# Will this change to a Trainium2 kernel pass its check?

The kernel runs 3 model parts in a row (unet, mamba780, pythia1b) on the 8 cores of one Trainium2 chip. It is written with Tile and Bass and kept as a source tree under src/, which a build step joins into one file. The check builds it, runs it in the instruction-level simulator with the race detector on, and compares the outputs with a reference. The source before the change passes.

## The change

~~~diff
--- a/src/common/vectors.py
+++ b/src/common/vectors.py
@@ -10,13 +10,13 @@
     ("dtc", "const", 4576, (96, 5), F32),
     ("vm", "const", 4608, (128, 19), F32),
     ("vp", "const", 4704, (128, 80), F32),
-    ("vrow_t", "w_pythia", 36864, (4, 512), BF),
-    ("vrow_p", "w_pythia", 38144, (80, 128), BF),
-    ("vrow_g", "w_pythia", 38400, (3, 128), BF),
-    ("vrow_h", "w_pythia", 38656, (6, 128), BF),
-    ("dtsrc", "w_pythia", 38912, (3, 6), BF),
-    ("dtrow", "w_pythia", 38944, (3, 96), BF),
-    ("headsel", "w_pythia", 39168, (6, 3, 128), F32),
+    ("vrow_t", "w_pythia", 65536, (4, 512), BF),
+    ("vrow_p", "w_pythia", 66560, (80, 128), BF),
+    ("vrow_g", "w_pythia", 66816, (3, 128), BF),
+    ("vrow_h", "w_pythia", 67072, (6, 128), BF),
+    ("dtsrc", "w_pythia", 67328, (3, 6), BF),
+    ("dtrow", "w_pythia", 67360, (3, 96), BF),
+    ("headsel", "w_pythia", 67584, (6, 3, 128), F32),
 ]
 UNET = ("g_r1", "b_r1", "b_c1c", "time", "g_r2", "b_r2", "b_c2c", "g_at", "b_at", "b_o")
 HEAD = dict(bq_own=0, bk_own=1, bv_own=2, bq_sh=3, bk_sh=4, bv_sh=5)
--- a/src/loads.py
+++ b/src/loads.py
@@ -36,15 +36,15 @@
                + [(s.wdb, s.wdb[:, 0:10, 96:128], rows(low[0:1280], 10)), (s.wdb, s.wdb[:, 10:12, 96:128], rows(low[1280:1536], 2))])
 def scores(k):
     s, i = k.s, k.i
-    return 10, repeated(s.wz, i["mamba780_w_z"][:, :], [(0, 5), (5, 10)])
+    return 8, (repeated(s.wz, i["mamba780_w_z"][:, :], [(0, 5), (5, 10)]) + by_chunk(s.pk, i["pythia1b_w_k"][:, :], 2) + by_chunk(s.pv, i["pythia1b_w_v"][:, :], 2))
 def keys(k):
-    return 13, cache(k.s.kn, k.i["pythia1b_k_past"])
+    return 15, cache(k.s.kn, k.i["pythia1b_k_past"])
+def proj(k):
+    return 2, by_chunk(k.s.po, k.i["pythia1b_w_o"][:, :], 2)
 def project(k):
-    return 7, by_chunk(k.s.wmo, k.i["mamba780_w_o"][:, :], 3) + by_chunk(k.s.pup, k.i["pythia1b_w_up"][:, :], 8)
+    return 4, by_chunk(k.s.wmo, k.i["mamba780_w_o"][:, :], 3) + by_chunk(k.s.pup, k.i["pythia1b_w_up"][:, :], 8)
 def tail(k):
-    return 2, by_chunk(k.s.pk, k.i["pythia1b_w_k"][:, :], 2)
-def tail_out(k):
-    return 4, by_chunk(k.s.pv, k.i["pythia1b_w_v"][:, :], 2)
-def norm(k):
-    return 6, cache(k.s.val, k.i["pythia1b_v_past"]) + by_chunk(k.s.po, k.i["pythia1b_w_o"][:, :], 2) + by_chunk(k.s.pdown, k.i["pythia1b_w_down"][:, :], 8)
+    return 15, cache(k.s.val, k.i["pythia1b_v_past"])
+def mix(k):
+    return 2, by_chunk(k.s.pdown, k.i["pythia1b_w_down"][:, :], 8)
 
--- a/src/mamba/output.py
+++ b/src/mamba/output.py
@@ -1,14 +1,13 @@
-from src.common import exchange, stream
+from src.common import exchange
 from src.common.types import OP, X
 from src.mamba.config import EPS, OUT, TAIL
 INNER = 3072
-def tail(k, loads):
+def tail(k):
     nc, s = k.nc, k.s
     with exchange.opened(k, [s.mg24all[:], s.ss24all[:]], 2) as cc:
         exchange.gather(k, cc, [(s.mg24all[:], s.mg24[:].rearrange("p n t -> p (n t)"), "R p f -> S p R f", None), (s.ss24all[:], s.ss24[:], "R p f -> S (R p) f", None)])
     done = {(k.pe, 2): [s.mg24all[:], s.ss24all[:], s.onesf[:], s.wmo[:]], (k.dve, 2): [s.y1t[:], s.r24[:], s.xres24[:], *k.whole(6, 7)], (k.pool, 1): [s.r24[:], s.mhalf[:]]}
     with k.tc.tile_critical(name="mamba_tail_out", done=done):
-        stream.issue(k, done, loads, [(k.pe, 1)])
         for c in range(24):
             m = nc.tensor.matmul(k.bank(6, TAIL, OUT), lhsT=s.mg24all[:, c // 3, TAIL * (c % 3) : TAIL * (c % 3) + TAIL], rhs=s.wmo[:, c, :], start=c == 0, stop=c == 23)
         m.then_inc(k.pe, 1)
@@ -19,29 +18,27 @@
         nc.gpsimd.tensor_tensor(s.r24[:, 1:2], s.r24[:, 0:1], s.mhalf[0:TAIL], OP.pow).then_inc(k.pool, 1)
         nc.vector.wait_ge(k.pool, 1)
         nc.vector.scalar_tensor_tensor(s.y1t[:], k.bank(6, TAIL, OUT), s.r24[:, 1:2], s.xres24[:], OP.mult, OP.add).then_inc(k.dve, 1)
-def everything(k):
+def scales(k):
     nc, s = k.nc, k.s
-    v = nc.vector
-    rows = [k.y1d[128 * tt : 128 * tt + 128, :] for tt in range(3)]
+    done = {(k.pool, 1): [s.r2[:], s.mhalf[:]], (k.dve, 2): [s.ssall[:], s.r2[:]]}
+    with k.tc.tile_critical(name="mamba_scales", done=done):
+        nc.vector.reduce_sum(s.r2[:, 0:3], s.ssall[:].rearrange("p r f -> p (r f)").rearrange("p (q t) -> p t q", t=3), axis=X).then_inc(k.dve, 1)
+        nc.vector.wait_ge(k.dve, 1)
+        nc.vector.tensor_scalar(s.r2[:, 0:3], s.r2[:, 0:3], 1.0 / INNER, EPS, OP.mult, OP.add).then_inc(k.dve, 1)
+        nc.gpsimd.wait_ge(k.dve, 2)
+        nc.gpsimd.tensor_tensor(s.r2[:, 3:6], s.r2[:, 0:3], s.mhalf[:].broadcast_to([128, 3]), OP.pow).then_inc(k.pool, 1)
+def block(k, tt):
+    nc, s = k.nc, k.s
+    rows, y = k.y1d[128 * tt : 128 * tt + 128, :], getattr(s, f"y1_{tt}")
     x = [s.mgall0, s.mgall1, s.mgall2]
-    with exchange.opened(k, rows, 3) as cc:
-        done = {(k.pe, 3): [*(m[:] for m in x), s.wmo[:]], (k.pool, 1): [s.r2[:], s.mhalf[:]], (k.dve, 5): [s.ssall[:], s.r2[:], s.xres[:], *k.whole(0, 2, 4)]}
-        for tt in range(3):
-            done[(k.dve, 3 + tt)] = done.get((k.dve, 3 + tt), []) + [getattr(s, f"y1_{tt}")[:]]
-        with k.tc.tile_critical(name="mamba_out", done=done):
-            v.reduce_sum(s.r2[:, 0:3], s.ssall[:].rearrange("p r f -> p (r f)").rearrange("p (q t) -> p t q", t=3), axis=X).then_inc(k.dve, 1)
-            v.wait_ge(k.dve, 1)
-            v.tensor_scalar(s.r2[:, 0:3], s.r2[:, 0:3], 1.0 / INNER, EPS, OP.mult, OP.add).then_inc(k.dve, 1)
-            nc.gpsimd.wait_ge(k.dve, 2)
-            nc.gpsimd.tensor_tensor(s.r2[:, 3:6], s.r2[:, 0:3], s.mhalf[:].broadcast_to([128, 3]), OP.pow).then_inc(k.pool, 1)
-            v.wait_ge(k.pool, 1)
-            for tt in range(3):
-                for c in range(24):
-                    m = nc.tensor.matmul(k.bank(2 * tt, 128, OUT), lhsT=x[c % 3][:, c // 3, 128 * tt : 128 * tt + 128], rhs=s.wmo[:, c, :], start=c == 0, stop=c == 23)
-                m.then_inc(k.pe, 1)
-                v.wait_ge(k.pe, tt + 1)
-                v.scalar_tensor_tensor(getattr(s, f"y1_{tt}")[:], k.bank(2 * tt, 128, OUT), s.r2[:, 3 + tt : 4 + tt], s.xres[:, tt, :], OP.mult, OP.add).then_inc(k.dve, 1)
-        exchange.gather(k, cc, [(rows[tt], getattr(s, f"y1_{tt}")[:], "R p c -> S p (R c)", None) for tt in range(3)])
-    for tt in range(3):
-        nc.sync.dma_start(out=k.o[1][128 * tt : 128 * tt + 128, :], in_=rows[tt])
+    with exchange.opened(k, [rows], 1) as cc:
+        done = {(k.pe, 1): [*(m[:] for m in x), s.wmo[:]], (k.dve, 1): [y[:], s.r2[:], s.xres[:], *k.whole(2 * (tt % 2))]}
+        with k.tc.tile_critical(name=f"mamba_out{tt}", done=done):
+            for c in range(24):
+                m = nc.tensor.matmul(k.bank(2 * (tt % 2), 128, OUT), lhsT=x[c % 3][:, c // 3, 128 * tt : 128 * tt + 128], rhs=s.wmo[:, c, :], start=c == 0, stop=c == 23)
+            m.then_inc(k.pe, 1)
+            nc.vector.wait_ge(k.pe, 1)
+            nc.vector.scalar_tensor_tensor(y[:], k.bank(2 * (tt % 2), 128, OUT), s.r2[:, 3 + tt : 4 + tt], s.xres[:, tt, :], OP.mult, OP.add).then_inc(k.dve, 1)
+        exchange.gather(k, cc, [(rows, y[:], "R p c -> S p (R c)", None)])
+    nc.sync.dma_start(out=k.o[1][128 * tt : 128 * tt + 128, :], in_=rows)
 
--- a/src/mamba/ssd.py
+++ b/src/mamba/ssd.py
@@ -1,4 +1,4 @@
-from src.common import exchange
+from src.common import exchange, stream
 from src.common.types import FN, OP
 from src.common.vectors import G_O
 from src.mamba.config import HEADS, PAIRS, T
@@ -60,7 +60,7 @@
     mm(0), mm(1), mm(2), tile(0), mm(3), mm(4), tile(1), mm(5), tile(2)
     v.wait_ge(k.pe, SS[2])
     v.tensor_copy(s.ssrow[:], k.bank(6, 128, 9)).then_inc(k.dve, 1)
-def mix(k):
+def mix(k, loads):
     s = k.s
     dst = [s.mgall0, s.mgall1, s.mgall2, s.ssall]
     src = [s.mloc0, s.mloc1, s.mloc2, s.ssrow]
@@ -71,6 +71,7 @@
         for n in range(3):
             done[(k.dve, W[n] + 2)] = [src[n][:]]
         with k.tc.tile_critical(name="mamba_mix", done=done):
+            stream.issue(k, done, loads)
             tensor_engine(k)
             scalar_engine(k)
             vector_engine(k)
--- a/src/pythia/intake.py
+++ b/src/pythia/intake.py
@@ -1,5 +1,5 @@
 import concourse.bass as bass
-from src.common import exchange, stream
+from src.common import exchange
 from src.common.types import OP
 from src.common.vectors import COLS
 from src.common.warm import busy
@@ -9,13 +9,12 @@
     dst = s.yg[:, 0:1536].rearrange("b (r f) -> b r f", r=8)
     with exchange.opened(k, [dst], 1) as cc:
         exchange.gather(k, cc, [(dst, s.y1t[:], "R p f -> S p R f", None)])
-def norm(k, loads):
+def norm(k):
     nc, s = k.nc, k.s
     v = nc.vector
     used = [s.yg[:], s.lst[:], s.lmv[:], s.pn[:], s.hwa[:], s.hwm[:], s.vp[:]]
     done = {(k.pe, 1): [s.pn[:], s.ident[:], s.ones[:], *k.whole(6)], (k.dve, 10): [s.ha[:]], (k.dve, 14): [s.hm[:], *used, *k.whole(5)], (k.pool, 1): [s.lmv[:], s.mhalf[:]]}
     with k.tc.tile_critical(name="pythia_norm", done=done):
-        stream.issue(k, done, loads, [(k.dve, 1)])
         for c in range(3):
             v.bn_stats(s.lst[:, c, :], s.yg[:, 512 * c : 512 * c + 512]).then_inc(k.dve, 1)
         v.wait_ge(k.dve, 1)
@@ -28,7 +27,7 @@
         nc.gpsimd.tensor_tensor(s.lmv[:, 3:4], s.lmv[:, 2:3], s.mhalf[0:B], OP.pow).then_inc(k.pool, 1)
         v.wait_ge(k.pool, 1)
         v.tensor_scalar(s.pn[:], s.yg[:, 0:1536], s.lmv[:, 0:1], s.lmv[:, 3:4], OP.subtract, OP.mult).then_inc(k.dve, 1)
-        busy(k, 16, 6)
+        busy(k, 4, 6)
         nc.tensor.wait_ge(k.dve, 7)
         for c in range(12):
             m = nc.tensor.matmul(k.bank(5, 128, B, B * c), lhsT=s.pn[:, 128 * c : 128 * c + 128], rhs=s.ident[0:B, 0:B], start=True, stop=True)
--- a/src/schedule.py
+++ b/src/schedule.py
@@ -26,7 +26,7 @@
     steps.prepare(k)
     vectors.turn_pythia(k)
     m_in.prepare(k)
-    proj.output(k)
+    proj.output(k, loads.proj(k))
     m_pr.taps(k)
     cache.turn_keys(k, 0, 6, (6, 7))
 def mamba(k):
@@ -35,19 +35,22 @@
     m_in.local_moves(k)
     m_tail.tail(k, loads.tail(k))
     gates.gate(k, 0)
-    m_out.tail(k, loads.tail_out(k))
+    m_out.tail(k)
     p_in.receive(k)
-    cache.turn_keys(k, 6, 12, (6, 7))
     gates.gate(k, 1)
+def pythia(k):
+    p_in.norm(k)
     gates.gate(k, 2)
     gates.grams(k)
-def pythia(k):
-    p_in.norm(k, loads.norm(k))
-    k.nc.sync.dma_start(out=k.o[0][:, :], in_=k.y0d[:, 0:1280])
-    ssd.mix(k)
+    cache.turn_keys(k, 6, 12, (6, 7))
+    ssd.mix(k, loads.mix(k))
     heads.heads(k)
     p_in.residual(k)
-    m_out.everything(k)
     p_out.down(k)
+    m_out.scales(k)
+    m_out.block(k, 0)
     p_out.finish(k)
+    m_out.block(k, 1)
+    m_out.block(k, 2)
+    k.nc.sync.dma_start(out=k.o[0][:, :], in_=k.y0d[:, 0:1280])
 
--- a/src/unet/attention.py
+++ b/src/unet/attention.py
@@ -51,9 +51,9 @@
         for tt in range(NT[h]):
             m = t.matmul(k.bank(BANKP[h], 64, 128, 128 * tt), lhsT=hd.tok[h][:, tt, :], rhs=s.ident[:], start=True, stop=True)
         m.then_inc(k.pe, 1)
-    values(0), values(1), first("s", 0, 0), first("s", 1, 0), first(0, 0, 1), turn("s"), first(0, 1, 2)
-    second("s", 0, 2), second("s", 1, 2), second("s", 2, 2), first(0, 2, 3), first(0, 3, 4), second("s", 3, 3), values(2)
-    first(1, 0, 5), first(1, 1, 6), turn(0), values(3)
+    values(0), values(1), busy(k, 8, 5), first("s", 0, 0), first("s", 1, 0), busy(k, 2, 5), first(0, 0, 1), busy(k, 2, 5)
+    turn("s"), first(0, 1, 2), busy(k, 2, 5), second("s", 0, 2), second("s", 1, 2), second("s", 2, 2), first(0, 2, 3), busy(k, 2, 6)
+    first(0, 3, 4), second("s", 3, 3), values(2), first(1, 0, 5), busy(k, 2, 6), first(1, 1, 6), busy(k, 1, 6), turn(0), values(3)
     second(0, 0, 7), second(0, 1, 7), second(0, 2, 7), mix("s"), first(1, 2, 7), second(0, 3, 9), first(1, 3, 8), back("s")
     mix(0), busy(k, 3, 6), turn(1), second(1, 0, 14), second(1, 1, 14), second(1, 2, 14), back(0), second(1, 3, 15), busy(k, 2, 6), mix(1), busy(k, 3, 6), back(1), busy(k, 6, 6)
 def scalar_engine(k, hd):
--- a/src/unet/proj.py
+++ b/src/unet/proj.py
@@ -1,9 +1,9 @@
-from src.common import exchange
+from src.common import exchange, stream
 from src.common.types import OP
 from src.common.vectors import UNET
 from src.common.warm import busy
 from src.unet.config import T
-def output(k):
+def output(k, loads):
     nc, s = k.nc, k.s
     t, v, a = nc.tensor, nc.vector, nc.scalar
     steps = [(s.wos[:, i, :], s.mixs_all[:].rearrange("p r f -> p (r f)")[:, i * T : i * T + T]) for i in range(4)]
@@ -13,6 +13,7 @@
         done = {(k.pe, 2): [s.wos[:], s.wo0[:], s.wo1[:], s.mixs_all[:], s.mix0_all[:], s.mix1_all[:]], (k.pe, 5): [s.qsel[:], s.pb[:], s.ident[:], s.ones[:], *k.whole(6)],
                 (k.dve, 1): [s.y0a[:]], (k.dve, 2): [s.y0b[:], s.x1a[:], s.x1b[:], s.uvec[:], *k.whole(0, 2)], (k.act, 3): [s.y0tok[:], s.pb[:], *k.whole(2, 4, 5)]}
         with k.tc.tile_critical(name="unet_proj", done=done):
+            stream.issue(k, done, loads, [(k.pe, 1)])
             for lo, hi in ((0, 4), (4, 12), (12, 20)):
                 if lo == 12:
                     busy(k, 12, 6)
~~~

## Review

The diff moves seven tiles of src/common/vectors.py in region w_pythia from offsets 36864 to 39168 up to 65536 to 67584, and loads pk, pv and po earlier. The question for this search, taken from the region name in that hunk, is which other tiles are placed in w_pythia, at which offsets, and how the region itself is placed.

~~~text
$ grep -rnE 'w_pythia|\("(pk|pv|po|pup|pdown|wz|wmo|kn|val)"' src
src/mamba/plan.py:3:    ("wz", "w_mamba", 0, (128, 12, 384), BF),
src/mamba/plan.py:4:    ("wmo", "w_mamba", 9216, (128, 24, 192), BF),
src/pythia/plan.py:3:    ("pdown", "w_unet", 0, (128, 8, 2048), BF),
src/pythia/plan.py:4:    ("pq", "w_pythia", 0, (128, 16, 256), BF),
src/pythia/plan.py:5:    ("pk", "w_pythia", 8192, (128, 16, 256), BF),
src/pythia/plan.py:6:    ("pv", "w_pythia", 16384, (128, 16, 256), BF),
src/pythia/plan.py:7:    ("pup", "w_pythia", 24576, (128, 16, 1024), BF),
src/pythia/plan.py:8:    ("kn", "w_unet", 18432, (128, 24, 256), BF),
src/pythia/plan.py:9:    ("po", "w_pythia", 57344, (128, 2, 2048), BF),
src/pythia/plan.py:10:    ("kt", "w_pythia", 65536, (128, 2, 24, 128), BF),
src/pythia/plan.py:11:    ("val", "w_mamba", 18432, (128, 24, 256), BF),
src/pythia/plan.py:33:    ("up", "w_pythia", 0, (128, 8, 24), F32),
src/pythia/plan.py:34:    ("part", "w_pythia", 768, (128, 384), F32),
src/pythia/plan.py:35:    ("parts8", "w_pythia", 2304, (128, 8, 48), F32),
src/pythia/plan.py:36:    ("fsum", "w_pythia", 3840, (128, 48), F32),
src/pythia/plan.py:37:    ("xb", "w_pythia", 4064, (24, 256), F32),
src/pythia/plan.py:38:    ("bsl", "w_pythia", 5088, (24, 2, 256), BF),
src/pythia/plan.py:39:    ("xsl", "w_pythia", 6112, (24, 256), BF),
src/pythia/plan.py:40:    ("res", "w_pythia", 6624, (24, 256), BF),
src/pythia/plan.py:41:    ("out2", "w_pythia", 8192, (24, 2048), BF),
src/common/arena.py:7:    "w_pythia": (70816, 77824),
src/common/vectors.py:13:    ("vrow_t", "w_pythia", 36864, (4, 512), BF),
src/common/vectors.py:14:    ("vrow_p", "w_pythia", 38144, (80, 128), BF),
src/common/vectors.py:15:    ("vrow_g", "w_pythia", 38400, (3, 128), BF),
src/common/vectors.py:16:    ("vrow_h", "w_pythia", 38656, (6, 128), BF),
src/common/vectors.py:17:    ("dtsrc", "w_pythia", 38912, (3, 6), BF),
src/common/vectors.py:18:    ("dtrow", "w_pythia", 38944, (3, 96), BF),
src/common/vectors.py:19:    ("headsel", "w_pythia", 39168, (6, 3, 128), F32),
~~~

The list shows kt at 65536 with (128, 2, 24, 128) BF, which is 12288 bytes up to 77824, so the seven moved tiles now lie inside kt; before they lay inside pup. The question, from those tile names, is which lines read or write headsel, dtsrc, dtrow, the vrow tiles and kt, and where turn_keys and turn_pythia stand.

~~~text
$ grep -rnE 'headsel|dtsrc|dtrow|vrow_|s\.kt\b|turn_keys|turn_pythia|\.kn\b|VROWS|vrow' src
src/pythia/cache.py:1:def turn_keys(k, first, last, banks):
src/pythia/cache.py:4:    done = {(k.pe, n): [s.kn[:], s.ident[:]], (k.act, n - n // 2): [s.kt[:], *k.whole(banks[0])], (k.dve, n // 2): [s.kt[:], *k.whole(banks[1])]}
src/pythia/cache.py:11:                m = nc.tensor.matmul(k.bank(banks[i % 2], 128, 128, 128 * q), lhsT=s.kn[:, 2 * g + q // 2, 128 * (q % 2) : 128 * (q % 2) + 128], rhs=s.ident[:], start=True, stop=True)
src/pythia/cache.py:16:                nc.vector.tensor_copy(s.kt[:, :, 2 * g : 2 * g + 2, :], src).then_inc(k.dve, 1)
src/pythia/cache.py:19:                nc.scalar.copy(s.kt[:, :, 2 * g : 2 * g + 2, :], src).then_inc(k.act, 1)
src/pythia/heads.py:29:            m = t.matmul(k.bank(5, 128, 1, b), lhsT=s.kt[:, e, b, :], rhs=s.qb[:, e, b : b + 1], start=e == 0, stop=e == 1)
src/pythia/heads.py:87:            (k.pe, 9): [s.pswap[:], s.identf[:], s.ones[:], s.onesf[:], s.kt[:], s.val[:], *inner, *k.whole(5)],
src/schedule.py:27:    vectors.turn_pythia(k)
src/schedule.py:31:    cache.turn_keys(k, 0, 6, (6, 7))
src/schedule.py:40:    cache.turn_keys(k, 6, 12, (6, 7))
src/common/consts.py:39:    g.memset(s.vrow_h[:], 0.0)
src/common/consts.py:66:    g.memset(s.headsel[:], 0.0)
src/common/consts.py:67:    by_half = s.headsel[:].rearrange("h a (b e) -> h a b e", b=2)
src/common/consts.py:69:    g.memset(s.dtrow[:], 0.0)
src/common/consts.py:73:    g.memset(s.vrow_p[:], 0.0)
src/common/consts.py:74:    g.memset(s.vrow_t[:, 384:512], 0.0)
src/common/vectors.py:3:    ("vrow_u", "const", 3712, (10, 160), BF),
src/common/vectors.py:13:    ("vrow_t", "w_pythia", 36864, (4, 512), BF),
src/common/vectors.py:14:    ("vrow_p", "w_pythia", 38144, (80, 128), BF),
src/common/vectors.py:15:    ("vrow_g", "w_pythia", 38400, (3, 128), BF),
src/common/vectors.py:16:    ("vrow_h", "w_pythia", 38656, (6, 128), BF),
src/common/vectors.py:17:    ("dtsrc", "w_pythia", 38912, (3, 6), BF),
src/common/vectors.py:18:    ("dtrow", "w_pythia", 38944, (3, 96), BF),
src/common/vectors.py:19:    ("headsel", "w_pythia", 39168, (6, 3, 128), F32),
src/common/vectors.py:29:    return [(0, k.s.vrow_u, [(k.s.vrow_u[n : n + 1, :], src[:, :] if len(src.shape) == 2 else src[:].unsqueeze(0)) for n, src in enumerate(srcs)])]
src/common/vectors.py:34:            m = k.nc.tensor.matmul(k.bank(6, 128, 10, 16 * n)[32 * q : 32 * q + 32], lhsT=s.vrow_u[:, 4 if n else q : 160 : 5], rhs=s.ident[0:10, 0:10], start=True, stop=True)
src/common/vectors.py:40:            (2, s.vrow_h, [(s.vrow_h[n : n + 1, :], k.own(src, 128).unsqueeze(0)) for n, src in enumerate(srcs)]
src/common/vectors.py:41:             + [(s.vrow_h[n + 3 : n + 4, 0:64], k.shared(src).unsqueeze(0)) for n, src in enumerate(srcs)])]
src/common/vectors.py:43:    k.nc.tensor.matmul(k.bank(6, 128, 6), lhsT=k.s.vrow_h[:], rhs=k.s.ident[0:6, 0:6], start=True, stop=True)
src/common/vectors.py:48:    return [(3, s.vrow_t, [(s.vrow_t[:, 0:384], k.own(taps, 384)), (s.vrow_t[:, 480:512], taps[:, k.low()])]),
src/common/vectors.py:49:            (4, s.vrow_g, [(s.vrow_g[:], i["mamba780_g_o"][:].rearrange("(r c) -> r c", c=128))]),
src/common/vectors.py:50:            (5, s.dtsrc, [(s.dtsrc[n : n + 1, :], i["mamba780_" + name][:].unsqueeze(0)) for n, name in enumerate(("dt_bias", "a_log", "skip"))]),
src/common/vectors.py:56:        t.matmul(k.bank(6, 128, 4, 4 * n), lhsT=s.vrow_t[:, 128 * n : 128 * n + 128], rhs=s.ident[0:4, 0:4], start=True, stop=True)
src/common/vectors.py:57:    t.matmul(k.bank(6, 128, 3, G_O), lhsT=s.vrow_g[:], rhs=s.ident[0:3, 0:3], start=True, stop=True)
src/common/vectors.py:60:    nc.vector.tensor_copy(s.dtrow[:].rearrange("r (a b) -> r a b", a=3)[:, :, 0:6], s.dtsrc[:].unsqueeze(1).broadcast_to([3, 3, 6]))
src/common/vectors.py:61:    t.matmul(k.bank(6, 96, 3, 32), lhsT=s.dtrow[:], rhs=s.ident[0:3, 0:3], start=True, stop=True)
src/common/vectors.py:64:        t.matmul(k.bank(6, 128, 1, 40 + a), lhsT=s.headsel[:, a, :], rhs=s.dtc[0:6, 2:3], start=True, stop=True)
src/common/vectors.py:69:    return [(7, s.vrow_p, [(s.vrow_p[r : r + n, :], src[:].rearrange("(r c) -> r c", c=128)) for (r, n), src in rows]
src/common/vectors.py:70:             + [(s.vrow_p[COLS[n][0] : COLS[n][0] + 1, 0:32], i["pythia1b_" + n][:, :]) for n in ("cos", "sin")])]
src/common/vectors.py:71:def turn_pythia(k):
(46 lines in all)
~~~

The region w_pythia is named in src/common/arena.py line 7 with the pair 70816 and 77824, and no printed line so far shows how one tile that overlays another is opened or ordered. The question for src/common/arena.py is how tiles of one region that share bytes are created, and whether a later tile waits for the release of an earlier one.

~~~text
$ cat -n src/common/arena.py | sed -n '1,75p'
1	from types import SimpleNamespace
2	from src.common.types import BF, F32, P
3	TOTAL = 212480
4	ZONES = {
5	    "w_unet": (0, 34560),
6	    "w_mamba": (34560, 36256),
7	    "w_pythia": (70816, 77824),
8	    "late": (148640, 12288),
9	    "const": (160928, 10752),
10	    "act": (171680, 40800),
11	}
12	SIZE = {BF: 2, F32: 4}
13	def width(shape, dtype):
14	    n = SIZE[dtype]
15	    for d in shape[1:]:
16	        n *= d
17	    return n
18	def place(nc, plans):
19	    nc.alloc_sbuf_tensor("slab_head", [P, 8], F32)
20	    base = nc.sbuf_base + (-nc.sbuf_base) % 128
21	    nc.alloc_sbuf_tensor("slab", [P, (TOTAL + 128) // 4], F32)
22	    s = SimpleNamespace()
23	    for name, zone, offset, shape, dtype in (row for plan in plans for row in plan):
24	        start, size = ZONES[zone]
25	        assert offset % 32 == 0 and offset + width(shape, dtype) <= size, (name, offset, width(shape, dtype), size)
26	        setattr(s, name, nc.alloc_sbuf_tensor_at(name, list(shape), dtype, offset=base + start + offset))
27	    return s
28	def banks(nc):
29	    out = []
30	    for b in (0, 2):
31	        pair = nc.alloc_psum_tensor(f"bank{b}", [P, 1024], F32)
32	        out += [(pair, 0), (pair, 512)]
33	    return out + [(nc.alloc_psum_tensor(f"bank{b}", [P, 512], F32), 0) for b in range(4, 8)]
~~~

The arena places every tile by fixed address, so kt at 65536 to 77824 and the moved tiles truly share bytes, and no slot wait is set there. The question for src/schedule.py, from the hunks there, is the full program order of the vector turns, turn_keys, gates, norm, mix, and the loads passed to each.

~~~text
$ cat -n src/schedule.py | sed -n '1,60p'
1	from src import loads
2	from src.common import consts, stream, vectors
3	from src.mamba import gates, intake as m_in, output as m_out, project as m_pr, ssd, steps, tail as m_tail
4	from src.pythia import cache, heads, intake as p_in, output as p_out
5	from src.unet import attention as u_at, conv, intake as u_in, proj, qkv as u_qkv
6	def run(k):
7	    with k.tc.manual_schedule():
8	        unet(k)
9	        mamba(k)
10	        pythia(k)
11	def unet(k):
12	    stream.start(k, loads.start(k), vectors.residues(k), loads.first(k))
13	    consts.first(k)
14	    consts.second(k)
15	    k.read_index()
16	    stream.vectors(k, "unet_biases", vectors.heads(k), loads.second(k))
17	    u_in.intake(k)
18	    conv.first(k, loads.conv0(k), consts.third)
19	    stream.vectors(k, "mamba_vectors", vectors.mamba(k))
20	    vectors.turn_heads(k)
21	    conv.second(k, loads.conv1(k))
22	    stream.vectors(k, "pythia_vectors", vectors.pythia(k))
23	    u_qkv.project(k, loads.qkv(k))
24	    u_at.attend(k, loads.scores(k), loads.keys(k))
25	    vectors.turn_mamba(k)
26	    steps.prepare(k)
27	    vectors.turn_pythia(k)
28	    m_in.prepare(k)
29	    proj.output(k)
30	    m_pr.taps(k)
31	    cache.turn_keys(k, 0, 6, (6, 7))
32	def mamba(k):
33	    proj.send_rows(k)
34	    m_pr.project(k, loads.project(k))
35	    m_in.local_moves(k)
36	    m_tail.tail(k, loads.tail(k))
37	    gates.gate(k, 0)
38	    m_out.tail(k, loads.tail_out(k))
39	    p_in.receive(k)
40	    cache.turn_keys(k, 6, 12, (6, 7))
41	    gates.gate(k, 1)
42	    gates.gate(k, 2)
43	    gates.grams(k)
44	def pythia(k):
45	    p_in.norm(k, loads.norm(k))
46	    k.nc.sync.dma_start(out=k.o[0][:, :], in_=k.y0d[:, 0:1280])
47	    ssd.mix(k)
48	    heads.heads(k)
49	    p_in.residual(k)
50	    m_out.everything(k)
51	    p_out.down(k)
52	    p_out.finish(k)
~~~

The hunks in src/mamba/ssd.py, src/unet/proj.py and src/pythia/intake.py add or drop stream.issue, once without a wait list. The question is how stream.issue is defined in src/common/stream.py: which engine queue it uses, what its wait list does, and what a load without one waits for.

~~~text
$ grep -rnE . src/common/stream.py
1:SLOTS = 16
2:DEPTH = 3
3:def issue(k, done, loads, gate=()):
4:    first, units = loads
5:    for sem, value in gate:
6:        k.nc.sync.wait_ge(sem, value)
7:    for n, (tensor, dst, src) in enumerate(units):
8:        if n >= DEPTH:
9:            k.nc.sync.wait_ge(k.ring[(first + n - DEPTH) % SLOTS], 16)
10:        k.nc.sync.dma_start(out=dst, in_=src).then_inc(k.ring[(first + n) % SLOTS], 16)
11:        done[(k.ring[(first + n) % SLOTS], 16)] = [tensor[:]]
12:def together(k, done, slot, tensor, parts, queue):
13:    for dst, src in parts:
14:        queue.dma_start(out=dst, in_=src).then_inc(k.small[slot], 16)
15:    done[(k.small[slot], 16 * len(parts))] = [tensor[:]]
16:def vectors(k, name, loads, more=(0, [])):
17:    done = {}
18:    with k.tc.tile_critical(name=name, done=done):
19:        issue(k, done, more)
20:        for slot, tensor, parts in loads:
21:            together(k, done, slot, tensor, parts, k.nc.sync)
22:def start(k, x, first, weights):
23:    done = {}
24:    with k.tc.tile_critical(name="first_loads", done=done):
25:        issue(k, done, x)
26:        for slot, tensor, parts in first:
27:            together(k, done, slot, tensor, parts, k.nc.scalar)
28:        issue(k, done, weights, [(k.small[slot], 16 * len(parts))])
~~~

The arena shows fixed addresses only; val at 18432 in w_mamba, kn at 18432 and pdown at 0 in w_unet were listed earlier, and the diff moves the loads of val and pdown. The question is which other tiles the plan in src/mamba/plan.py places beside val, wz and wmo, with each offset and zone.

~~~text
$ grep -rnE '\("[a-z0-9_]+", "' src/mamba/plan.py
3:    ("wz", "w_mamba", 0, (128, 12, 384), BF),
4:    ("wmo", "w_mamba", 9216, (128, 24, 192), BF),
5:    ("wu", "w_mamba", 18432, (128, 12, 384), BF),
6:    ("wdt", "w_mamba", 33024, (128, 12, 6), BF),
7:    ("wdb", "w_mamba", 33184, (128, 12, 128), BF),
9:    ("mgall0", "late", 0, (128, 8, 384), BF),
10:    ("mgall1", "late", 6144, (128, 8, 384), BF),
11:    ("mgall2", "w_mamba", 0, (128, 8, 384), BF),
12:    ("xg", "act", 0, (128, 12, 384), BF),
13:    ("sel5", "w_unet", 15616, (26, 5, 128), BF),
14:    ("act3", "act", 10752, (128, 3, 384), BF),
15:    ("bcall", "w_unet", 4096, (32, 8, 384), BF),
16:    ("gate", "act", 14592, (128, 3, 384), BF),
17:    ("rbc", "act", 16896, (128, 384), F32),
18:    ("parts", "act", 18432, (96, 384), BF),
19:    ("vdt", "act", 19200, (128, 3, 384), BF),
20:    ("gt", "act", 21504, (128, 768), BF),
22:    ("xres", "act", 25344, (128, 3, 192), BF),
24:    ("u", "act", 27648, (128, 3, 400), BF),
25:    ("ub", "act", 30048, (128, 400), BF),
26:    ("bcl", "act", 30848, (32, 384), BF),
27:    ("sq", "act", 31648, (128, 4, 384), BF),
28:    ("dtv", "act", 34720, (96, 384), F32),
29:    ("run", "act", 36256, (96, 384), F32),
30:    ("rem", "act", 37792, (96, 384), F32),
31:    ("hi", "act", 39328, (96, 384), BF),
32:    ("rt", "act", 40096, (128, 8), F32),
33:    ("dtt", "act", 40128, (128, 3, 6), F32),
34:    ("pexp", "act", 40224, (96, 6, 24), BF),
35:    ("gate24", "act", 40512, (128, 3, 24), F32),
36:    ("xres24", "late", 10240, (24, 192), BF),
37:    ("ones96", "late", 10624, (96, 384), F32),
38:    ("g24", "act", 27648, (128, 3, 24), BF),
39:    ("ex24", "act", 27808, (128, 3, 6, 24), BF),
40:    ("m24", "act", 28672, (128, 3, 6, 24), BF),
41:    ("w24", "act", 29536, (128, 3, 24), F32),
42:    ("q24", "act", 29824, (128, 3, 24), BF),
43:    ("mg24", "act", 29984, (128, 3, 24), BF),
44:    ("ss24", "act", 30144, (1, 24), F32),
45:    ("mg24all", "act", 30240, (128, 8, 72), BF),
(50 lines in all)
~~~

The changed schedule puts norm before gate 2 and grams, and the plan puts bcall (4096) and sel5 (15616) in w_unet, where pdown spans 0 to 32768 and kn begins at 18432. From the moved gates calls, the question for src/mamba/gates.py is which tiles and PSUM banks gate and grams read, and under which done entries they are released.

~~~text
$ cat -n src/mamba/gates.py | sed -n '1,60p'
1	from src.common.types import FN
2	from src.mamba.config import CHUNKS, ORDER, PAIRS, T
3	def gate(k, n):
4	    nc, s = k.nc, k.s
5	    done = {(k.pe, 1): [s.wz[:], s.xg[:]], (k.dve, 1): [s.rbc[:], *k.whole(2)], (k.act, 1): [s.gate[:], s.wtmp[:]]}
6	    with k.tc.tile_critical(name=f"mamba_gate{n}", done=done):
7	        for i, c in enumerate(ORDER):
8	            m = nc.tensor.matmul(k.bank(2 + n % 2, 128, T), lhsT=s.wz[:, c, 128 * n : 128 * n + 128], rhs=s.xg[:, c, :], start=i == 0, stop=i == CHUNKS - 1)
9	        m.then_inc(k.pe, 1)
10	        nc.vector.wait_ge(k.pe, 1)
11	        nc.vector.tensor_mul(s.wtmp[:], k.bank(2 + n % 2, 128, T), s.rbc[:]).then_inc(k.dve, 1)
12	        nc.scalar.wait_ge(k.dve, 1)
13	        nc.scalar.activation(s.gate[:, n, :], s.wtmp[:], FN.Silu).then_inc(k.act, 1)
14	def grams(k):
15	    nc, s = k.nc, k.s
16	    with k.tc.tile_critical(name="mamba_grams", done={(k.pe, 1): [s.bcall[:]], (k.act, 1): [s.gt[:], *k.whole(0)]}):
17	        for b, at, n in PAIRS:
18	            for q in range(4):
19	                m = nc.tensor.matmul(k.bank(0, 128, n, at), lhsT=s.bcall[:, q, 128 * b : 128 * b + 128], rhs=s.bcall[:, 4 + q, T - n : T], start=q == 0, stop=q == 3)
20	        m.then_inc(k.pe, 1)
21	        nc.scalar.wait_ge(k.pe, 1)
22	        nc.scalar.copy(s.gt[:], k.bank(0, 128, 768)).then_inc(k.act, 1)
~~~

Gate n reads wz, xg and rbc and writes wtmp and gate; grams reads bcall on the tensor engine and lists it at pe 1, line 16. pdown, now loaded in mamba_mix, covers bcall and kn. The question for src/mamba/ssd.py, from its hunk, is whether mix itself reads bcall or another w_unet tile, and what its done list and semaphores hold.

~~~text
$ cat -n src/mamba/ssd.py | sed -n '1,80p'
1	from src.common import exchange
2	from src.common.types import FN, OP
3	from src.common.vectors import G_O
4	from src.mamba.config import HEADS, PAIRS, T
5	D, Y, SS = (1, 2, 4, 6, 9, 11), (3, 5, 7, 10, 12, 14), (8, 13, 15)
6	E, SQ = (1, 2, 3, 5, 6, 8), (4, 7, 9)
7	MM, W = (1, 2, 3, 7, 8, 12), (4, 9, 13)
8	def tensor_engine(k):
9	    s, t = k.s, k.nc.tensor
10	    def d(h):
11	        if h >= 2:
12	            t.wait_ge(k.act, E[h - 2])
13	        for b, at, n in PAIRS:
14	            out = k.bank(2 * (h % 2), 128, n, at)
15	            t.matmul(out, lhsT=s.sel[:, h, :], rhs=s.parts[:, T - n : T], start=True, stop=False)
16	            t.matmul(out, lhsT=s.parts[:, 128 * b : 128 * b + 128], rhs=s.nsel[:, h : h + 1].broadcast_to([96, n]), start=False, stop=False)
17	            m = t.matmul(k.bank(2 * (h % 2), 128, 128, at), lhsT=s.ident[:], rhs=s.negmask[:], start=False, stop=True)
18	        m.then_inc(k.pe, 1)
19	    def y(h):
20	        t.wait_ge(k.dve, MM[h])
21	        for i, (b, at, n) in enumerate(sorted(PAIRS)):
22	            m = t.matmul(k.bank(4 + h // 2 % 2, 128, n, T - n)[64 * (h % 2) : 64 * (h % 2) + 64], lhsT=s.vdt[:, b, 64 * h : 64 * h + 64], rhs=s.mm[:, h % 2, at : at + n],
23	                         start=i == 0, stop=i == 2)
24	        m.then_inc(k.pe, 1)
25	    def ss(a):
26	        t.wait_ge(k.act, SQ[a])
27	        for tt in range(3):
28	            m = t.matmul(k.bank(6, 128, 1, 3 * a + tt), lhsT=s.msq[:, 128 * tt : 128 * tt + 128], rhs=s.ones[:, 0:1], start=True, stop=True)
29	        m.then_inc(k.pe, 1)
30	    d(0), d(1), y(0), d(2), y(1), d(3), y(2), ss(0), d(4), y(3), d(5), y(4), ss(1), y(5), ss(2)
31	def scalar_engine(k):
32	    s, a = k.s, k.nc.scalar
33	    def exp(h):
34	        a.wait_ge(k.pe, D[h])
35	        if h >= 2:
36	            a.wait_ge(k.dve, MM[h - 2])
37	        a.activation(s.dx[:, h % 2, :], k.bank(2 * (h % 2), 128, 768), FN.Exp).then_inc(k.act, 1)
38	    def square(n):
39	        a.wait_ge(k.dve, W[n] + 1)
40	        if n:
41	            a.wait_ge(k.pe, SS[n - 1])
42	        a.activation(s.msq[:], s.wtmp[:], FN.Square).then_inc(k.act, 1)
43	    exp(0), exp(1), exp(2), square(0), exp(3), exp(4), square(1), exp(5), square(2)
44	def vector_engine(k):
45	    s, v = k.s, k.nc.vector
46	    def mm(h):
47	        v.wait_ge(k.act, E[h])
48	        if h >= 2:
49	            v.wait_ge(k.pe, Y[h - 2])
50	        v.tensor_mul(s.mm[:, h % 2, :], s.dx[:, h % 2, :], s.gt[:]).then_inc(k.dve, 1)
51	    def tile(n):
52	        v.wait_ge(k.pe, Y[2 * n + 1])
53	        if n:
54	            v.wait_ge(k.act, SQ[n - 1])
55	        v.scalar_tensor_tensor(s.wtmp[:], s.act3[:, n, :], s.skipv[:, n : n + 1], k.bank(4 + n % 2, 128, T), OP.mult, OP.add).then_inc(k.dve, 1)
56	        v.wait_ge(k.dve, W[n])
57	        v.tensor_mul(s.wtmp[:], s.wtmp[:], s.gate[:, n, :]).then_inc(k.dve, 1)
58	        v.wait_ge(k.dve, W[n] + 1)
59	        v.tensor_scalar(getattr(s, f"mloc{n}")[:], s.wtmp[:], s.vm[:, G_O + n : G_O + n + 1], None, OP.mult).then_inc(k.dve, 1)
60	    mm(0), mm(1), mm(2), tile(0), mm(3), mm(4), tile(1), mm(5), tile(2)
61	    v.wait_ge(k.pe, SS[2])
62	    v.tensor_copy(s.ssrow[:], k.bank(6, 128, 9)).then_inc(k.dve, 1)
63	def mix(k):
64	    s = k.s
65	    dst = [s.mgall0, s.mgall1, s.mgall2, s.ssall]
66	    src = [s.mloc0, s.mloc1, s.mloc2, s.ssrow]
67	    with exchange.opened(k, [d[:] for d in dst], 4) as cc:
68	        inner = [s.dx[:], s.mm[:], s.wtmp[:], s.msq[:]]
69	        done = {(k.pe, 15): [*inner, s.sel[:], s.nsel[:], s.parts[:], s.ident[:], s.negmask[:], s.vdt[:], s.ones[:]], (k.act, 9): [*inner, *k.whole(0, 2)],
70	                (k.dve, 16): [*inner, s.gt[:], s.act3[:], s.skipv[:], s.gate[:], s.vm[:], s.ssrow[:], *k.whole(4, 5, 6)]}
71	        for n in range(3):
72	            done[(k.dve, W[n] + 2)] = [src[n][:]]
73	        with k.tc.tile_critical(name="mamba_mix", done=done):
74	            tensor_engine(k)
75	            scalar_engine(k)
76	            vector_engine(k)
77	        exchange.gather(k, cc, [(d[:], x[:], "R p f -> S p R f", None) for d, x in zip(dst, src)])
~~~

The lines showed mix reading sel, nsel, parts, vdt, act3, gate and gt and writing dx, mm, wtmp, msq and the mloc tiles, with no bcall; the zones of several are not shown yet. From ssd.py lines 68 to 70, the diff and src/pythia/intake.py in it, the question is where these, the norm tiles and other w_unet tiles lie.

~~~text
$ grep -rnE '\("[a-z0-9_]+", "w_unet"|"(dx|mm|msq|mloc[0-9]*|sel|nsel|negmask|y1_[0-9]|y1t|wtmp|ssrow|ssall|r2|r24|yg|lst|lmv|pn|hwa|hwm|ha|hm|qb|y0a|y0b|y0tok|mixs_all|mix0_all|mix1_all)", "|f"(mloc|y1_)' src
src/mamba/output.py:30:            done[(k.dve, 3 + tt)] = done.get((k.dve, 3 + tt), []) + [getattr(s, f"y1_{tt}")[:]]
src/mamba/output.py:43:                v.scalar_tensor_tensor(getattr(s, f"y1_{tt}")[:], k.bank(2 * tt, 128, OUT), s.r2[:, 3 + tt : 4 + tt], s.xres[:, tt, :], OP.mult, OP.add).then_inc(k.dve, 1)
src/mamba/output.py:44:        exchange.gather(k, cc, [(rows[tt], getattr(s, f"y1_{tt}")[:], "R p c -> S p (R c)", None) for tt in range(3)])
src/mamba/plan.py:13:    ("sel5", "w_unet", 15616, (26, 5, 128), BF),
src/mamba/plan.py:15:    ("bcall", "w_unet", 4096, (32, 8, 384), BF),
src/mamba/plan.py:21:    *[(f"mloc{n}", "act", 23040 + 768 * n, (128, 384), BF) for n in range(3)],
src/mamba/plan.py:23:    *[(f"y1_{n}", "act", 26496 + 384 * n, (128, 192), BF) for n in range(3)],
src/mamba/plan.py:47:    ("y1t", "act", 31488, (24, 192), BF),
src/mamba/plan.py:48:    ("r24", "act", 31872, (24, 2), F32),
src/mamba/plan.py:49:    ("dx", "act", 27648, (128, 2, 768), BF),
src/mamba/plan.py:50:    ("mm", "act", 30720, (128, 2, 768), BF),
src/mamba/plan.py:51:    ("wtmp", "act", 33792, (128, 384), F32),
src/mamba/plan.py:52:    ("msq", "act", 35328, (128, 384), BF),
src/mamba/plan.py:53:    ("ssrow", "act", 36096, (128, 9), F32),
src/mamba/plan.py:54:    ("ssall", "const", 9504, (128, 8, 9), F32),
src/mamba/plan.py:55:    ("r2", "act", 36160, (128, 6), F32),
src/mamba/ssd.py:59:        v.tensor_scalar(getattr(s, f"mloc{n}")[:], s.wtmp[:], s.vm[:, G_O + n : G_O + n + 1], None, OP.mult).then_inc(k.dve, 1)
src/pythia/plan.py:3:    ("pdown", "w_unet", 0, (128, 8, 2048), BF),
src/pythia/plan.py:8:    ("kn", "w_unet", 18432, (128, 24, 256), BF),
src/pythia/plan.py:12:    ("yg", "const", 5184, (24, 2048), BF),
src/pythia/plan.py:13:    ("lst", "const", 9280, (24, 4, 6), F32),
src/pythia/plan.py:14:    ("lmv", "const", 9376, (24, 4), F32),
src/pythia/plan.py:15:    ("hwa", "w_mamba", 33184, (128, 16, 24), F32),
src/pythia/plan.py:16:    ("ha", "w_mamba", 34720, (128, 16, 24), BF),
src/pythia/plan.py:17:    ("hwm", "w_unet", 32768, (128, 16, 24), F32),
src/pythia/plan.py:18:    ("pn", "act", 36288, (24, 1536), BF),
src/pythia/plan.py:19:    ("hm", "act", 39360, (128, 16, 24), BF),
src/pythia/plan.py:21:    ("qb", "w_mamba", 31296, (128, 2, 24), BF),
src/common/consts.py:11:    ("negmask", "const", 1376, (128, 128), BF),
src/common/consts.py:12:    ("sel", "const", 1632, (96, 6, 128), BF),
src/common/consts.py:13:    ("nsel", "const", 3168, (96, 6), BF),
src/unet/plan.py:3:    ("wc1", "w_unet", 0, (128, 3, 10, 160), BF),
src/unet/plan.py:4:    ("wc2", "w_unet", 9600, (128, 3, 10, 160), BF),
src/unet/plan.py:5:    ("wqkv", "w_unet", 19200, (128, 10, 576), BF),
src/unet/plan.py:6:    ("wo0", "w_unet", 30720, (64, 8, 160), BF),
src/unet/plan.py:8:    ("wos", "w_unet", 33280, (64, 4, 160), BF),
src/unet/plan.py:11:    ("mix0_all", "w_unet", 4096, (64, 8, 512), BF),
src/unet/plan.py:12:    ("mix1_all", "act", 10240, (64, 8, 512), BF),
src/unet/plan.py:13:    ("mixs_all", "act", 18432, (64, 8, 256), BF),
src/unet/plan.py:34:    ("y0b", "w_unet", 12288, (32, 512), BF),
(48 lines in all)
~~~

The plans show hwm at 32768, just past pdown, norm tiles apart from the gate 2 and grams tiles, and dx, mm, wtmp and msq in act. The next question, from the attention hunk, is whether the added busy calls on banks 5 and 6 hit live data in src/unet/attention.py.

~~~text
$ cat -n src/unet/attention.py | sed -n '1,80p'
1	from src.common import exchange, stream
2	from src.common.types import FN, OP, X
3	from src.common.vectors import head
4	from src.common.warm import busy
5	from src.unet.config import V_OWN
6	from src.unet.intake import pieces
7	NT = {"s": 2, 0: 4, 1: 4}
8	SLOT = {"s": 2, 0: 0, 1: 1}
9	S1, TURN = {"s": (2, 3), 0: (4, 6, 10, 11), 1: (13, 14, 21, 23)}, {"s": 5, 0: 15, 1: 26}
10	S2, PV, BACK = {"s": (7, 8, 9, 12), 0: (17, 18, 19, 22), 1: (27, 28, 29, 31)}, {"s": 20, 0: 25, 1: 32}, {"s": 24, 0: 30, 1: 33}
11	BANK2 = {"s": (2, 3, 7, 2), 0: (3, 7, 2, 3), 1: (7, 2, 3, 7)}
12	BANKP = {"s": 4, 0: 5, 1: 4}
13	ROW, EXP = {"s": 2, 0: 7, 1: 14}, {"s": (3, 4, 5, 6), 0: (9, 10, 11, 12), 1: (15, 16, 17, 18)}
14	MAX, NORM, COPY = {"s": (1, 2), 0: (3, 4, 5, 6), 1: (7, 8, 11, 12)}, {"s": 10, 0: 14, 1: 17}, {0: 15, 1: 18}
15	class Heads:
16	    def __init__(self, s):
17	        self.q, self.k = {"s": s.qs, 0: s.q0, 1: s.q1}, {"s": s.ks, 0: s.k0, 1: s.k1}
18	        self.pt = {"s": s.pt0, 0: s.pt1, 1: s.pt0}
19	        self.tok = {"s": s.mixtoks, 0: s.mixtok0, 1: s.mixtok1}
20	        self.mix = {"s": s.mixs, 0: s.mix0, 1: s.mix1}
21	def tensor_engine(k, hd):
22	    s, t = k.s, k.nc.tensor
23	    x = pieces(k, "a")
24	    def first(h, tt, free):
25	        t.wait_ge(k.dve, free)
26	        t.matmul(k.bank(tt % 2), lhsT=hd.q[h][0:64, 128 * tt : 128 * tt + 128], rhs=hd.k[h][0:64], start=True, stop=True).then_inc(k.pe, 1)
27	    def values(tt):
28	        for c in range(10):
29	            m = t.matmul(k.bank(4 + tt // 2, 128, 192, 192 * (tt % 2)), lhsT=x[c % 5][:, c // 5, 128 * tt : 128 * tt + 128], rhs=s.wqkv[:, c, V_OWN : V_OWN + 192],
30	                         start=c == 0, stop=c == 9)
31	        if tt % 2:
32	            m.then_inc(k.pe, 1)
33	    def turn(h):
34	        t.wait_ge(k.dve, MAX[h][-1])
35	        for tt in range(NT[h]):
36	            m = t.matmul(k.bank(6, 1, 128, 128 * tt), lhsT=s.negm[:, 4 * SLOT[h] + tt : 4 * SLOT[h] + tt + 1], rhs=s.ident[:], start=True, stop=True)
37	        m.then_inc(k.pe, 1)
38	    def second(h, rt, free):
39	        t.wait_ge(k.act, free)
40	        t.matmul(k.bank(BANK2[h][rt], 128, 128 * NT[h]), lhsT=hd.k[h][:, 128 * rt : 128 * rt + 128], rhs=hd.q[h][:], start=True, stop=True).then_inc(k.pe, 1)
41	        if h != "s":
42	            busy(k, 2, 6)
43	    def mix(h):
44	        t.wait_ge(k.act, max(EXP[h][3], 8))
45	        for tt in range(NT[h]):
46	            for rt in range(4):
47	                m = t.matmul(k.bank(BANKP[h], 128, 65, 66 * tt), lhsT=hd.pt[h][:, rt, 128 * tt : 128 * tt + 128], rhs=s.vaug[:, rt, SLOT[h], 0:65], start=rt == 0, stop=rt == 3)
48	        m.then_inc(k.pe, 1)
49	    def back(h):
50	        t.wait_ge(k.dve, NORM[h])
51	        for tt in range(NT[h]):
52	            m = t.matmul(k.bank(BANKP[h], 64, 128, 128 * tt), lhsT=hd.tok[h][:, tt, :], rhs=s.ident[:], start=True, stop=True)
53	        m.then_inc(k.pe, 1)
54	    values(0), values(1), first("s", 0, 0), first("s", 1, 0), first(0, 0, 1), turn("s"), first(0, 1, 2)
55	    second("s", 0, 2), second("s", 1, 2), second("s", 2, 2), first(0, 2, 3), first(0, 3, 4), second("s", 3, 3), values(2)
56	    first(1, 0, 5), first(1, 1, 6), turn(0), values(3)
57	    second(0, 0, 7), second(0, 1, 7), second(0, 2, 7), mix("s"), first(1, 2, 7), second(0, 3, 9), first(1, 3, 8), back("s")
58	    mix(0), busy(k, 3, 6), turn(1), second(1, 0, 14), second(1, 1, 14), second(1, 2, 14), back(0), second(1, 3, 15), busy(k, 2, 6), mix(1), busy(k, 3, 6), back(1), busy(k, 6, 6)
59	def scalar_engine(k, hd):
60	    s, a = k.s, k.nc.scalar
61	    def values(half, pe):
62	        a.wait_ge(k.pe, pe)
63	        a.copy(s.vaug[:, 2 * half : 2 * half + 2, :, 0:64], k.bank(4 + half, 128, 384).rearrange("p (t h e) -> p t h e", t=2, h=3)).then_inc(k.act, 1)
64	    def row(h):
65	        a.wait_ge(k.pe, TURN[h])
66	        a.copy(hd.q[h][64:65, :], k.bank(6, 1, 128 * NT[h])).then_inc(k.act, 1)
67	    def exps(h, *rts):
68	        for rt in rts:
69	            a.wait_ge(k.pe, S2[h][rt])
70	            a.activation(hd.pt[h][:, rt, 0 : 128 * NT[h]], k.bank(BANK2[h][rt], 128, 128 * NT[h]), FN.Exp, scale=0.125).then_inc(k.act, 1)
71	    values(0, 1), row("s"), exps("s", 0, 1, 2, 3), row(0), values(1, 16), exps(0, 0, 1, 2, 3)
72	    a.wait_ge(k.pe, BACK["s"])
73	    a.activation(s.mixs[:], k.bank(4, 64, 256), FN.Identity, bias=head(s, "bv_sh")[0:64]).then_inc(k.act, 1)
74	    row(1), exps(1, 0, 1, 2, 3)
75	def vector_engine(k, hd):
76	    s, v = k.s, k.nc.vector
77	    def maxima(h, *tts):
78	        for tt in tts:
79	            v.wait_ge(k.pe, S1[h][tt])
80	            v.reduce_max(s.negm[:, 4 * SLOT[h] + tt : 4 * SLOT[h] + tt + 1], k.bank(tt % 2), axis=X, negate=True).then_inc(k.dve, 1)
~~~

Bank 5 is first written by values(2), lines 29 and 55, and second("s", 0, 2) waits for the row copy of bank 6, so the added busy calls overwrite nothing live on those lines. From stream.issue and the loads hunk, the question is which issue calls carry gates, what ring slots each load takes, and who reads bcall, wu and val.

~~~text
$ grep -rnE 'stream\.issue|s\.wu\b|s\.wdt\b|s\.wdb\b|s\.bcall|s\.val\b|s\.pdown|return [0-9]+, |return unet_slots|"w_mamba", 2|def busy|range\(n\)|s\.ring|k\.ring|ring =' src
src/mamba/gates.py:16:    with k.tc.tile_critical(name="mamba_grams", done={(k.pe, 1): [s.bcall[:]], (k.act, 1): [s.gt[:], *k.whole(0)]}):
src/mamba/gates.py:19:                m = nc.tensor.matmul(k.bank(0, 128, n, at), lhsT=s.bcall[:, q, 128 * b : 128 * b + 128], rhs=s.bcall[:, 4 + q, T - n : T], start=q == 0, stop=q == 3)
src/mamba/output.py:11:        stream.issue(k, done, loads, [(k.pe, 1)])
src/mamba/tail.py:10:    done = {(k.pe, 8): [*every, s.bcall[:], s.nsel[:], s.negmask[:], s.dtv[:], s.identf[:], *k.whole(0, 2, 4, 5, 6)], (k.act, 1): [s.ex24[:], *k.whole(4)],
src/mamba/tail.py:13:        stream.issue(k, done, loads)
src/mamba/tail.py:25:                m = t.matmul(k.bank(3, 128, TAIL, TAIL * b), lhsT=s.bcall[:, q, 128 * b : 128 * b + 128], rhs=s.bcall[:, 4 + q, CUT:T], start=q == 0, stop=q == 3)
src/mamba/project.py:22:        return t.matmul(k.bank(BANK[n], 128, T), lhsT=s.wu[:, c, 128 * n : 128 * n + 128], rhs=s.xg[:, c, :], start=i == 0, stop=i == CHUNKS - 1)
src/mamba/project.py:32:        last = [tile(0, c, i), tile(1, c, i), t.matmul(k.bank(6, 128, T), lhsT=s.wdb[:, c, :], rhs=s.xg[:, c, :], start=i == 0, stop=i == CHUNKS - 1)]
src/mamba/project.py:91:    with exchange.opened(k, [s.bcall[:]], 1) as cc:
src/mamba/project.py:92:        done = {(k.pe, 24): [*x, s.sel5[:], s.wu[:], s.wz[:], s.wdb[:], s.dtap[:], s.btap[:], s.ones[:], s.identf[:], s.u[:], s.ub[:], s.sq[:], s.rt[:], s.xg[:], *k.whole(*range(8))],
src/mamba/project.py:97:            stream.issue(k, done, loads, [(k.dve, 10)])
src/mamba/project.py:101:        exchange.gather(k, cc, [(s.bcall[:], s.bcl[:], "R p f -> S p R f", None)])
src/mamba/steps.py:5:    nc.gpsimd.memset(s.wdb[:, :, 0:96], 0.0)
src/mamba/steps.py:7:        nc.gpsimd.tensor_copy(s.wdb[:, :, 32 * part : 32 * part + 6], s.wdt[:])
src/pythia/intake.py:18:        stream.issue(k, done, loads, [(k.dve, 1)])
src/pythia/output.py:8:        done = {(k.pe, 1): [s.pdown[:], s.hid[:], s.po[:], s.mixk[:]], (k.dve, 1): [s.part[:], *k.whole(7)]}
src/pythia/output.py:12:                    t.matmul(k.bank(7, 128, B, B * n), lhsT=s.pdown[:, c, 128 * n : 128 * n + 128], rhs=s.hid[:, c, :], start=n == 0 and c == 0, stop=False, skip_group_check=True)
src/pythia/cache.py:6:        for i in range(n):
src/pythia/heads.py:45:            m = t.matmul(k.bank(6, 128, 1, B * e + b), lhsT=s.val[:, b, 128 * e : 128 * e + 128], rhs=s.ptk[:, b : b + 1], start=True, stop=True)
src/pythia/heads.py:87:            (k.pe, 9): [s.pswap[:], s.identf[:], s.ones[:], s.onesf[:], s.kt[:], s.val[:], *inner, *k.whole(5)],
src/common/warm.py:3:def busy(k, n, bank):
src/common/warm.py:4:    for _ in range(n):
src/common/kit.py:7:        self.ring = [tc.alloc_semaphore(f"load{n}") for n in range(16)]
src/common/stream.py:9:            k.nc.sync.wait_ge(k.ring[(first + n - DEPTH) % SLOTS], 16)
src/common/stream.py:10:        k.nc.sync.dma_start(out=dst, in_=src).then_inc(k.ring[(first + n) % SLOTS], 16)
src/common/stream.py:11:        done[(k.ring[(first + n) % SLOTS], 16)] = [tensor[:]]
src/unet/conv.py:52:            stream.issue(k, done, loads, [(k.pe, 3)])
src/unet/attention.py:100:            stream.issue(k, done, loads, [(k.pe, 3)])
src/unet/attention.py:101:            stream.issue(k, done, behind, [(k.pe, 16)])
src/unet/qkv.py:14:        stream.issue(k, done, loads, [(k.pe, 1)])
src/loads.py:14:    return [(w, w[:, step * i : step * i + step, :], chunks[:, step * i : step * i + step, :]) for i in range(n)]
src/loads.py:19:    return 0, [(k.s.xt, k.s.xt[:], k.i["unet_x"][:, :].rearrange("(a p) c -> p a c", p=128))]
src/loads.py:21:    return 1, taps(k.s.wc1, k.i["unet_w_c1"])
src/loads.py:23:    return 4, attention(k, "q", 0, 256)[0:1] + attention(k, "k", 128, 320)[0:1]
src/loads.py:25:    return 6, taps(k.s.wc2, k.i["unet_w_c2"]) + attention(k, "q", 0, 256)[1:] + attention(k, "k", 128, 320)[1:] + attention(k, "v", 384, 512)[0:1]
src/loads.py:29:    return 12, (attention(k, "v", 384, 512)[1:] + [(s.wos, s.wos[:], out[1024:1280, :].rearrange("(i p) n -> p i n", p=64)), (s.wo0, s.wo0[:], by_head[0]), (s.wo1, s.wo1[:], by_head[1])]
src/loads.py:35:    return 2, (repeated(s.wdt, i["mamba780_w_dt"][:, :], [(0, 10)]) + repeated(s.wu, k.own(u[:, :], 384), half)
src/loads.py:36:               + [(s.wdb, s.wdb[:, 0:10, 96:128], rows(low[0:1280], 10)), (s.wdb, s.wdb[:, 10:12, 96:128], rows(low[1280:1536], 2))])
src/loads.py:39:    return 10, repeated(s.wz, i["mamba780_w_z"][:, :], [(0, 5), (5, 10)])
src/loads.py:41:    return 13, cache(k.s.kn, k.i["pythia1b_k_past"])
(44 lines in all)
~~~

src/mamba/tail.py line 13 already issues without a gate, and bcall is read at gates.py line 19 and tail.py line 25, both before mix issues pdown. From stream.issue's done entries, the question for docs is whether tile_critical makes each engine, the sync queue included, wait at entry for earlier readers of overlapping bytes, and how its semaphores are cleared.

~~~text
$ grep -rnE '[Cc]ritical' docs
(library or docs, not printed)
~~~

The printed lines do not show how a section orders earlier readers of overlapping bytes, nor how its semaphores are cleared. Still open: ring slot reuse, src/pythia/output.py past line 12, the body of src/mamba/tail.py, and plan line 8.

## Verdict

1. The change loads pk, pv, po and val earlier and pdown later, moves seven vector tiles, reorders norm, gate 2, grams and key turns, splits the output, and adds busy matmuls.
2. The vector tiles lay in pup's bytes; now they lie in kt (65536 to 77824). schedule.py lines 25 to 31 turn the mamba and pythia vectors before turn_keys first writes kt. pk, pv and po share no bytes with the moved tiles.
3. The risk that weighs most is pdown (w_unet 0 to 32768) over bcall (4096) and kn (18432). Formerly norm loaded it after grams. Norm now precedes grams, but the load moved to mix, after grams and turn_keys. grams lists bcall at pe 1 (gates.py line 16), and cache.py line 4 lists kn. Mix reads no bcall.
4. norm's pn (36288) and hm (39360), hwa, ha and hwm miss the gate 2 and grams tiles.
5. val overlays wu, which project.py line 92 lists at pe 24 before the tail section. tail.py's other reads and plan line 8 are open.
6. Apart from the added busy calls, values(2) is the first in the attention section to write bank 5; bank 6 is reused after second("s", 0, 2) waits for the row copy.
7. Output blocks use listed banks 0 and 2; y1, xres and r2 are apart from pn and hm. Finish was not read. The clearing of ring slots stays open. These open points likely hold.

Forecast: passes.

## The check

~~~text
tile_stack_unet_mamba780_pythia1b.py: 35 modules, 1559 lines
Relative error of output 0 in the simulator: 3.061e-03
Relative error of output 1 in the simulator: 4.607e-03
Relative error of output 2 in the simulator: 5.397e-03
1 passed
~~~

## What the pass rests on

The check passed with three relative errors of at most 5.397e-03, which agrees with passes but does not show why. Of the orders read, turn_keys(6, 12) standing before mix guards kn at 18432 in w_unet, because pdown spans 0 to 32768 there. The question is whether swapping these two lines of src/schedule.py makes the check fail, and with which message.

The change moved the pdown load into mamba_mix, and pdown (w_unet 0 to 32768) covers the whole of kn (18432 to 30720). The program order in src/schedule.py, with turn_keys for groups 6 to 12 before ssd.mix, makes the tensor engine read kn before the load overwrites it. With the two lines swapped, the program order instead puts the load first, so the key turn reads bytes last written through pdown. The kernel should fail with a bad read of kn, named as potentially conflicting with pdown.

~~~diff
--- a/src/schedule.py
+++ b/src/schedule.py
@@ -42,8 +42,8 @@
     p_in.norm(k)
     gates.gate(k, 2)
     gates.grams(k)
+    ssd.mix(k, loads.mix(k))
     cache.turn_keys(k, 6, 12, (6, 7))
-    ssd.mix(k, loads.mix(k))
     heads.heads(k)
     p_in.residual(k)
     p_out.down(k)
~~~

The build likely succeeds, and the simulator then likely stops at a tensor engine matmul in src/pythia/cache.py line 11 with a bad read: kn's bytes are potentially conflicting with pdown.

~~~text
tile_stack_unet_mamba780_pythia1b.py: 35 modules, 1559 lines
E   concourse.bass_interp.WorkerFailure: Worker process crashed during simulation: 1 (exit code 1), 2 (exit code 1), 3 (exit code 1), 4 (exit code 1), 5 (exit code 1), 6 (exit code 1), 7 (exit code 1), 8 (exit code 1)
E   Worker 1 raised RuntimeError: Attempt to read data for sbuf tensor timed_kernel/kn_245 (id: 159) accessed memory that's potentially conflicting with
E     - timed_kernel/pdown_240 (debug: Some(OpDebugInfo(OpDebugInfoData { op_name: None, tensorizer_id: None, filename: Some("tile_stack_unet_mamba780_pythia1b.py"), lineno: Some(1378), bass_funcname: Some("common_arena__place"), kernel_name: Some("test_tile_stack_unet_mamba780_pythia1b:timed_kernel"), 
E    [len(self.mem_ids) = 192]
E   caused by RuntimeError: in instruction I-2553: OpDebugInfo(OpDebugInfoData { op_name: None, tensorizer_id: None, filename: Some("tile_stack_unet_mamba780_pythia1b.py"), lineno: Some(720), bass_funcname: Some("pythia_cache__turn_keys"), kernel_name: Some("test_tile_stack_unet_mamba780_pythia1b:timed_kernel"), 
E   (The other workers' errors are in this exception's `raised`, and on stderr.)
1 failed
~~~

## Why

In w_unet, pdown (0 to 32768) covers all of kn (18432 to 30720). The change moves the pdown load from norm in src/pythia/intake.py to mamba_mix in src/mamba/ssd.py, and src/schedule.py still calls turn_keys for groups 6 to 12 before ssd.mix. That version passed. With those two calls swapped and nothing else changed, worker 1 raised a RuntimeError in turn_keys: a read of kn met memory potentially conflicting with pdown. The runs do not isolate the other orders, such as grams reading bcall before pdown loads, the vector turns preceding the first write of kt, or the added busy matmuls.

In these runs, the kernel held where the last turn_keys stood before the section that loads pdown over kn, and failed where it stood after.

Read before the verdict: src/common/arena.py:1-75, src/schedule.py:1-60, src/mamba/gates.py:1-60, src/mamba/ssd.py:1-80, src/unet/attention.py:1-80.
